# Will this change to a Trainium2 kernel pass its check?

The kernel runs 3 model parts in a row (stable3, qwenmoe, mobilellm) on the 8 cores of one Trainium2 chip. It is written with Tile and Bass and kept as a source tree under src/, which a build step joins into one file. The check builds it, runs it in the instruction-level simulator with the race detector on, and compares the outputs with a reference. The source before the change passes.

## The change

~~~diff
--- a/src/common/consts.py
+++ b/src/common/consts.py
@@ -1,15 +1,15 @@
 import numpy as np
 from concourse import bass
 from concourse.masks import make_identity
-from src.common.base import BF, CORES, F32, P, Buf
+from src.common.base import BF, CORES, F32, P, Bank, Buf
 EPS = 1e-06
 BUFFERS = [
     Buf("c.eye", (P,), BF, "setup", "end"),
     Buf("c.ones", (P,), BF, "setup", "end"),
     Buf("c.who", (4,), F32, "setup", "end"),
     Buf("c.eps", (1,), F32, "setup", "end"),
-    Buf("c.spare", (1,), F32, "setup", "end", 1),
 ]
+BANKS = [Bank("warm", 1, (512,))]
 def who_table():
     table = np.zeros((CORES, P, 4), np.float32)
     table[0::2, :, 0] = 1.0
@@ -22,10 +22,11 @@
     nc.vector.memset(cx.ones[:], 1.0)
     cx.eps = cx.arena.sb("c.eps")
     nc.vector.memset(cx.eps[:], EPS)
-    cx.spare = cx.arena.sb("c.spare")
+def identify(cx):
+    nc = cx.nc
+    cx.pool_id, cx.dve_id = nc.gpsimd.partition_id(), nc.vector.partition_id()
     cx.who = cx.arena.sb("c.who")
     table = nc.inline_tensor(who_table(), name="who_table")
-    cx.pid = nc.scalar.partition_id()
-    nc.scalar.dma_start(out=cx.who[:], in_=table[bass.ds(cx.pid, 1), :, :].rearrange("c p f -> (c p) f"))
+    nc.gpsimd.dma_start(out=cx.who[:], in_=table[bass.ds(cx.pool_id, 1), :, :].rearrange("c p f -> (c p) f"))
     cx.is_even = cx.who[:, 0:1]
 
--- a/src/common/tables.py
+++ b/src/common/tables.py
@@ -1,8 +1,5 @@
-from src.common.base import ACT
-def preload(cx, func):
-    cx.nc.scalar.activation(cx.spare[:], cx.eps[:1], func)
 def silu(cx):
-    preload(cx, ACT.Silu)
+    cx.nc.scalar.preload_act_table_set("silu_and_others")
 def log_exp(cx):
-    preload(cx, ACT.Ln)
+    cx.nc.scalar.preload_act_table_set("natural_log_exp_and_others")
 
--- /dev/null
+++ b/src/common/warm.py
@@ -0,0 +1,5 @@
+def warm(cx, count, columns=128):
+    bank = cx.arena.ps("warm")
+    for _ in range(count):
+        cx.nc.tensor.matmul(bank[:, :columns], cx.eye[:], cx.eye[:, :columns], start=True, stop=True)
+
--- a/src/mobilellm/mlp.py
+++ b/src/mobilellm/mlp.py
@@ -26,7 +26,8 @@
     bank = a.ps("m.down")
     for j in range(J):
         for m in range(M):
-            nc.tensor.matmul(bank[:, j], cx.stream["m.down"][:, m, j::J], cx.m_hid[:, m], start=m == 0, stop=m == M - 1)
+            w = cx.stream["m.down"][:, m, 128 * j : 128 * (j + 1)]
+            nc.tensor.matmul(bank[:, j], w, cx.m_hid[:, m], start=m == 0, stop=m == M - 1)
     cx.stream.retire("m.down")
     cx.m_part = a.sb("m.part")
     nc.vector.tensor_copy(cx.m_part[:], bank[:])
--- a/src/mobilellm/oproj.py
+++ b/src/mobilellm/oproj.py
@@ -6,7 +6,7 @@
     for j in range(J):
         for c in range(6):
             rows = 128 if c < 3 else 64
-            nc.tensor.matmul(bank[:, j], w[:rows, c, j::J], cx.m_mix[:rows, c], start=c == 0, stop=c == 5)
+            nc.tensor.matmul(bank[:, j], w[:rows, c, 128 * j : 128 * (j + 1)], cx.m_mix[:rows, c], start=c == 0, stop=c == 5)
     cx.stream.retire("m.wo")
     cx.x3_part = a.sb("x3.part")
     out = cx.x3_part[:].rearrange("p (j t) -> p j t", t=12)
--- a/src/mobilellm/output.py
+++ b/src/mobilellm/output.py
@@ -6,7 +6,7 @@
     nc = cx.nc
     cx.y2_own = cx.arena.sb("y2.own")
     flat = cx.x3[:].rearrange("p j t -> p (j t)")
-    nc.gpsimd.tensor_copy(cx.y2_own[:], flat[:, bass.ds(nc.gpsimd.partition_id() * 54, 54)])
+    nc.gpsimd.tensor_copy(cx.y2_own[:], flat[:, bass.ds(cx.pool_id * 54, 54)])
 def share(cx):
     part = cx.m_part[:].rearrange("p j t -> p (j t)").rearrange("p (S f) -> p S f", S=8)
     cx.y2_slots = cx.exchange.send("y2.slots", part)
@@ -18,7 +18,7 @@
     cx.y2 = cx.exchange.send("y2", mine[:])[:].rearrange("p S f -> p (S f)").rearrange("p (j t) -> p j t", j=J)
 def rows(cx):
     y = cx.arena.sb("m.y")
-    view = y[:].rearrange("t (p j) -> t j p", j=J)
+    view = y[:].rearrange("t (j p) -> t j p", p=128)
     def place(i, n, bank):
         (cx.nc.scalar.copy if i else cx.nc.vector.tensor_copy)(view[:, i : i + n], bank)
     to_rows(cx, ["m.out0", "m.out3"], [cx.y2[:, j] for j in range(J)], 5, place)
--- a/src/mobilellm/plan.py
+++ b/src/mobilellm/plan.py
@@ -3,24 +3,24 @@
 from src.common.stream import Load, pieces
 from src.mobilellm.config import COUPLES, D, E, G, HID, J, KV, M, Q, ROWS, S, T
 BUFFERS = [
-    Buf("m.g", (2, J), BF, "setup", "m.mlp"),
-    Buf("m.cs", (2, 32), BF, "setup", "prepare"),
+    Buf("m.grows", (128,), BF, "s.norm", "prepare", 2 * J),
+    Buf("m.g", (2, J), BF, "prepare", "m.mlp"),
+    Buf("m.cs", (2, 32), BF, "s.norm", "prepare"),
     Buf("m.rope", (2, 2, 128), BF, "prepare", "m.rotate"),
     Buf("m.roll", (3, 64), BF, "prepare", "prepare"),
     Buf("m.pick", (KV, ROWS), BF, "prepare", "m.newvals", 12),
     Buf("m.qblk", (COUPLES, ROWS), BF, "prepare", "m.scores"),
     Buf("m.kT", (COUPLES, S + 2), BF, "m.keys", "m.scores"),
     Buf("m.own", (J, 12), F32, "m.qkv", "m.oproj"),
-    Buf("m.xg", (J, 12), BF, "m.qkv", "m.newvals"),
-    Buf("m.sq", (J, 12), BF, "m.qkv", "m.newvals"),
-    Buf("m.r", (12,), F32, "m.qkv", "m.newvals"),
-    Buf("m.rcol", (1,), F32, "m.newvals", "m.newvals", 12),
-    Buf("m.qk", (7, 12), BF, "prepare", "m.rotate"),
+    Buf("m.xg", (J, 12), BF, "m.qkv", "m.qkv"),
+    Buf("m.sq", (J, 12), BF, "m.qkv", "m.qkv"),
+    Buf("m.r", (12,), F32, "m.qkv", "m.qkv"),
+    Buf("m.qkv", (9, 12), BF, "prepare", "m.newvals"),
     Buf("m.v", (KV * E,), BF, "m.newvals", "m.newvals", 12),
     Buf("m.vrows", (E,), BF, "m.newvals", "m.values", ROWS),
-    Buf("m.top", (4,), F32, "m.scores", "m.weights", ROWS),
-    Buf("m.exp", (S + 2,), F32, "m.scores", "m.weights", ROWS),
-    Buf("m.prob", (S + 2,), BF, "m.scores", "m.weights", ROWS),
+    Buf("m.top", (4,), F32, "m.softmax", "m.weights", ROWS),
+    Buf("m.exp", (S + 2,), F32, "m.softmax", "m.weights", ROWS),
+    Buf("m.prob", (S + 2,), BF, "m.softmax", "m.weights", ROWS),
     Buf("m.diag", (ROWS,), BF, "m.weights", "m.values", ROWS),
     Buf("m.pT", (2, ROWS), BF, "m.weights", "m.values", 96),
     Buf("m.mix", (6, 12), BF, "m.values", "m.oproj"),
@@ -45,9 +45,9 @@
     Bank("m.kT1", 1, (5, S), BF),
     Bank("m.kT2", 2, (5, S), BF),
     Bank("m.stats", 3, (12,)),
-    Bank("m.rcol", 4, (1,), F32, 12),
-    Bank("m.qk", 2, (7, 12)),
-    Bank("m.v", 5, (KV * E,), F32, 12),
+    Bank("m.gT", 6, (2 * J,), BF),
+    Bank("m.qkv", 2, (9, 12)),
+    Bank("m.v", 5, (KV * E,), BF, 12),
     Bank("m.newk", 1, (2, 12)),
     Bank("m.rope", 3, (6, 12)),
     Bank("m.vrows", 5, (E,), F32, ROWS),
@@ -64,7 +64,7 @@
     Bank("m.out3", 3, (8, 128), BF, T),
 ]
 def _rows(name):
-    return lambda ins: ins[f"mobilellm_{name}"][:, :].rearrange("(p j) f -> p j f", j=J)
+    return lambda ins: ins[f"mobilellm_{name}"][:, :].rearrange("(j p) f -> p j f", p=128)
 def _cache(name, half):
     def source(ins):
         past = ins[f"mobilellm_{name}_past"][6 * half : 6 * half + 6, :, :, :]
--- a/src/mobilellm/prepare.py
+++ b/src/mobilellm/prepare.py
@@ -2,11 +2,16 @@
 from src.mobilellm.config import COUPLES, E, J, KV, ROWS, S, SCALE
 def load(cx):
     nc, a = cx.nc, cx.arena
-    cx.m_g, cx.m_cs = a.sb("m.g"), a.sb("m.cs")
+    cx.m_grows, cx.m_cs = a.sb("m.grows"), a.sb("m.cs")
     for i, name in enumerate(("mobilellm_g_a", "mobilellm_g_m")):
-        nc.gpsimd.dma_start(out=cx.m_g[:, i], in_=cx.ins[name].rearrange("(p j) -> p j", j=J))
+        nc.gpsimd.dma_start(out=cx.m_grows[J * i : J * (i + 1)], in_=cx.ins[name].rearrange("(j p) -> j p", p=128))
     for i, name in enumerate(("mobilellm_cos", "mobilellm_sin")):
         nc.gpsimd.dma_start(out=cx.m_cs[:, i], in_=cx.ins[name][0:1, :].to_broadcast([128, 32]))
+def gains(cx):
+    bank = cx.arena.ps("m.gT")
+    cx.nc.tensor.transpose(bank[:], cx.m_grows[:], cx.eye[: 2 * J, : 2 * J])
+    cx.m_g = cx.arena.sb("m.g")
+    cx.nc.vector.tensor_copy(cx.m_g[:].rearrange("p i j -> p (i j)"), bank[:])
 def rope_matrix(cx):
     nc = cx.nc
     cx.m_rope = cx.arena.sb("m.rope")
@@ -31,9 +36,9 @@
     for kv in range(KV):
         out = cx.m_pick[:, kv].rearrange("b (c k g) -> b c k g", k=KV, g=3)[:, :, kv]
         nc.gpsimd.tensor_copy(out, cx.eye[:12, :12].unsqueeze(2).to_broadcast([12, 12, 3]))
-    cx.m_qblk, cx.m_qk = cx.arena.sb("m.qblk"), cx.arena.sb("m.qk")
+    cx.m_qblk, cx.m_qkv = cx.arena.sb("m.qblk"), cx.arena.sb("m.qkv")
     nc.gpsimd.memset(cx.m_qblk[:], 0.0)
-    nc.gpsimd.memset(cx.m_qk[64:, 5:7], 0.0)
+    nc.gpsimd.memset(cx.m_qkv[64:, 6:9], 0.0)
 def pair(c, half):
     return 3 * c + half if c < 12 else 3 * (c - 12) + 2 + 18 * half
 def keys(cx):
--- a/src/mobilellm/qkv.py
+++ b/src/mobilellm/qkv.py
@@ -1,5 +1,5 @@
 from src.common.base import ACT, ALU
-from src.common.norms import row_rms, rsqrt
+from src.common.norms import row_rms
 from src.common.views import strided
 from src.mobilellm.config import D, E, G, J, KV, ROWS, S
 def tokens(cx):
@@ -9,33 +9,31 @@
     nc.scalar.activation(cx.m_sq[:], cx.x2[:], ACT.Square)
     nc.scalar.copy(cx.m_own[:], cx.x2[:])
 def _weights(cx, m, j):
-    q, k = cx.stream["m.q"][:, j], cx.stream["m.k"][:, j]
-    if m < 4:
-        return q[:, 128 * m : 128 * (m + 1)]
-    return k[:, 0:128] if m == 4 else q[:, 512:576] if m == 5 else k[:, 128:192]
+    name, lo, hi = [*[("q", 128 * i, 128 * i + 128) for i in range(4)], ("k", 0, 128), ("v", 0, 128), ("q", 512, 576), ("k", 128, 192), ("v", 128, 192)][m]
+    return cx.stream[f"m.{name}"][:, j, lo:hi]
 def project(cx):
     nc, a = cx.nc, cx.arena
-    bank, cx.m_r = a.ps("m.qk"), a.sb("m.r")
-    for m in range(7):
-        rows = 128 if m < 5 else 64
+    bank, cx.m_r = a.ps("m.qkv"), a.sb("m.r")
+    for m in range(9):
+        rows = 128 if m < 6 else 64
         for j in range(J):
             nc.tensor.matmul(bank[:rows, m], _weights(cx, m, j), cx.m_xg[:, j], start=j == 0, stop=j == J - 1)
         if m == 0:
             row_rms(cx, cx.m_r[:], a.ps("m.stats")[:], cx.m_sq, J, D)
-    cx.stream.retire("m.q", "m.k")
-    for rows, span in ((128, slice(0, 5)), (64, slice(5, 7))):
+    cx.stream.retire("m.q", "m.k", "m.v")
+    for rows, span in ((128, slice(0, 6)), (64, slice(6, 9))):
         n = span.stop - span.start
         r = cx.m_r[:rows].unsqueeze(1).to_broadcast([rows, n, 12])
-        nc.vector.tensor_tensor(cx.m_qk[:rows, span], bank[:rows, span], r, ALU.mult)
+        nc.vector.tensor_tensor(cx.m_qkv[:rows, span], bank[:rows, span], r, ALU.mult)
 TURNS = [
     (slice(0, 2), 0, slice(0, 3, 2), 0, 0),
     (slice(0, 1), 1, slice(1, 2), 0, 0),
     (slice(1, 3), 1, slice(0, 3, 2), 1, 1),
     (slice(2, 3), 0, slice(1, 2), 1, 1),
-    (slice(3, 6, 2), 0, slice(3, 6, 2), 0, 1),
+    (slice(3, 7, 3), 0, slice(3, 6, 2), 0, 1),
     (slice(3, 4), 1, slice(4, 5), 0, 1),
 ]
-KEY_TURNS = [(slice(4, 5), 0, slice(0, 1), 0, 0), (slice(4, 5), 1, slice(0, 1), 1, 1), (slice(6, 7), 0, slice(1, 2), 0, 1)]
+KEY_TURNS = [(slice(4, 5), 0, slice(0, 1), 0, 0), (slice(4, 5), 1, slice(0, 1), 1, 1), (slice(7, 8), 0, slice(1, 2), 0, 1)]
 def rotate(cx):
     nc, a = cx.nc, cx.arena
     qbank, kbank = a.ps("m.rope"), a.ps("m.newk")
@@ -43,7 +41,7 @@
         for src, half, to, first, last in turns:
             out = slice(64 * first, 64 * last + 64)
             w = cx.m_rope[:, which, half, : out.stop - out.start]
-            nc.tensor.matmul(bank[out, to], w, cx.m_qk[:, src], start=True, stop=True)
+            nc.tensor.matmul(bank[out, to], w, cx.m_qkv[:, src], start=True, stop=True)
     flat, step = cx.m_qblk[:].rearrange("p c r -> p (c r)"), ROWS + KV * G
     nc.scalar.copy(cx.m_kT[:, 0:12, S], kbank[:, 0])
     for half in range(2):
@@ -56,15 +54,10 @@
             nc.vector.tensor_copy(strided(flat[p], base, [[step, n], [1, G]]), src.rearrange("p g b -> p b g"))
 def new_values(cx):
     nc, a = cx.nc, cx.arena
-    rbank, vbank = a.ps("m.rcol"), a.ps("m.v")
-    for j in range(J):
-        nc.tensor.matmul(rbank[:], cx.m_sq[:, j], cx.ones[:, 0:1], start=j == 0, stop=j == J - 1)
-    for j in range(J):
-        nc.tensor.matmul(vbank[:], cx.m_xg[:, j], cx.stream["m.v"][:, j], start=j == 0, stop=j == J - 1)
-    cx.stream.retire("m.v")
-    rcol, v = a.sb("m.rcol"), a.sb("m.v")
-    rsqrt(cx, rcol[:], rbank[:], 1.0 / D, cx.eps[:12])
-    nc.vector.tensor_scalar(v[:], vbank[:], rcol[:], None, ALU.mult)
+    vbank, v = a.ps("m.v"), a.sb("m.v")
+    nc.tensor.transpose(vbank[:, 0:128], cx.m_qkv[:, 5], cx.eye[:])
+    nc.tensor.transpose(vbank[:, 128:192], cx.m_qkv[:64, 8], cx.eye[:64, :64])
+    nc.scalar.copy(v[:], vbank[:])
     bank = a.ps("m.vrows")
     for kv in range(KV):
         nc.tensor.matmul(bank[:], cx.m_pick[:, kv], v[:, E * kv : E * (kv + 1)], start=kv == 0, stop=kv == KV - 1)
--- a/src/qwenmoe/down.py
+++ b/src/qwenmoe/down.py
@@ -1,9 +1,7 @@
 from src.common.evac import spread
 from src.common.matmul import accumulate
-from src.qwenmoe.config import A, EXPERTS, J, NEXT, NEXT_T, ROWS
+from src.qwenmoe.config import A, EXPERTS, J, NEXT_T, ROWS
 PLACES = [("q.y0", 0, 5), ("q.y1", 5, 4), ("q.y2", 9, 4), ("q.y3", 13, 3)]
-def _columns(w, j):
-    return w[:, j:NEXT:A] if j < A else w[:, NEXT + 128 * (j - A) : NEXT + 128 * (j - A + 1)]
 def _jobs(cx, e, c, blocks):
     rows = ROWS[c]
     w = cx.stream[f"q.down{e}{c}"][:rows]
@@ -11,7 +9,7 @@
         for j in range(first, first + n):
             if j in blocks:
                 out, first_of_bank = cx.q_banks[name][:, j - first], e == 0 and c == 0 and j == first
-                yield out, _columns(w, j), cx.q_hid[:rows, e, c], first_of_bank, e == EXPERTS - 1 and c == 2
+                yield out, w[:, 128 * j : 128 * (j + 1)], cx.q_hid[:rows, e, c], first_of_bank, e == EXPERTS - 1 and c == 2
 def down(cx):
     cx.q_banks = {name: cx.arena.ps(name) for name, _, _ in PLACES}
     for e in range(EXPERTS):
--- a/src/qwenmoe/norm.py
+++ b/src/qwenmoe/norm.py
@@ -15,7 +15,7 @@
         nc.tensor.matmul(bank[:, e], cx.q_gates[:, e : e + 1].to_broadcast([T, 128]), cx.eye[:T, :T], start=True, stop=True)
     cx.q_gatesB, cx.q_pick = a.sb("q.gatesB"), a.sb("q.pick")
     nc.vector.tensor_copy(cx.q_gatesB[:], bank[:])
-    nc.gpsimd.tensor_copy(cx.q_pick[:], cx.eye[:T, bass.ds(nc.gpsimd.partition_id() // 2 * 12, 12)])
+    nc.gpsimd.tensor_copy(cx.q_pick[:], cx.eye[:T, bass.ds(cx.pool_id // 2 * 12, 12)])
 def norm(cx):
     nc, a = cx.nc, cx.arena
     cx.q_xg, cx.q_sq = a.sb("q.xg"), a.sb("q.sq")
--- a/src/qwenmoe/output.py
+++ b/src/qwenmoe/output.py
@@ -1,14 +1,15 @@
 from src.common.base import ALU
 from src.common.exchange import fold
 from src.common.transpose import to_rows
-from src.qwenmoe.config import A, J, NEXT, T
+from src.qwenmoe.config import A, J
 def share(cx):
     cx.x2_slots = cx.exchange.send("x2", cx.x2_part[:])
 def take(cx):
     cx.x2 = bank = cx.arena.ps("x2.sum")
     fold(cx, bank[:], cx.x2_slots, last=False)
     for j in range(A):
-        cx.nc.tensor.matmul(bank[:, j], cx.y0[:, j:NEXT:A], cx.q_pick[:], start=False, stop=j == A - 1, skip_group_check=True)
+        block = cx.y0[:, 128 * j : 128 * (j + 1)]
+        cx.nc.tensor.matmul(bank[:, j], block, cx.q_pick[:], start=False, stop=j == A - 1, skip_group_check=True)
 def send_rest(cx):
     cx.y1_slots = cx.exchange.send("y1.slots", cx.q_part[:].rearrange("p (R j) t -> p R (j t)", R=8))
 def sum_rest(cx):
@@ -16,19 +17,12 @@
     bank, mine = a.ps("y1.sum"), a.sb("y1.mine")
     fold(cx, bank[:], cx.y1_slots)
     nc.vector.tensor_copy(mine[:], bank[:])
-    cx.y1 = cx.exchange.send("y1", mine[:])[:].rearrange("p R (j t) -> p (R j) t", t=T)
+    cx.y1 = cx.exchange.send("y1", mine[:])[:].rearrange("p R (j t) -> p (R j) t", j=2)
 def rows(cx):
-    cx.q_y = y = cx.arena.sb("q.y")
-    def view(tile, i, n):
-        if i < A:
-            return tile[:, :NEXT].rearrange("t (p j) -> t j p", j=A)[:, i : i + n]
-        return tile[:, NEXT + 128 * (i - A) : NEXT + 128 * (i - A + n)].rearrange("t (j p) -> t j p", p=128)
+    y = cx.arena.sb("q.y")
     def place(i, n, bank):
-        for lo, hi in ((i, min(i + n, A)), (max(i, A), i + n)):
-            if lo < hi:
-                part = bank[:, lo - i : hi - i]
-                cx.nc.vector.tensor_tensor(view(y, lo, hi - lo), part, view(cx.y0, lo, hi - lo), ALU.add)
+        out, x = (tile[:, 128 * i : 128 * (i + n)].rearrange("t (j p) -> t j p", p=128) for tile in (y, cx.y0))
+        cx.nc.vector.tensor_tensor(out, bank, x, ALU.add)
     to_rows(cx, ["q.out6", "q.out7"], [cx.y1[:, j] for j in range(J)], 8, place)
-def store(cx):
-    cx.nc.sync.dma_start(out=cx.outs[1][:, :], in_=cx.q_y[:])
+    cx.nc.sync.dma_start(out=cx.outs[1][:, :], in_=y[:])
 
--- a/src/qwenmoe/plan.py
+++ b/src/qwenmoe/plan.py
@@ -40,12 +40,12 @@
                 def source(ins, name=name, e=e, half=half):
                     w = ins[f"qwenmoe_w_{name}"][e] if e < ROUTED else ins[f"qwenmoe_w_s{name[0]}"][:, :]
                     return w.rearrange("(p j) f -> p j f", j=J)[:, HALF * half : HALF * (half + 1)]
-                yield Load(f"q.{name}{e}{half}", (HALF, F), pieces(128, HALF, 4, source))
+                yield Load(f"q.{name}{e}{half}", (HALF, F), pieces(128, HALF, 2, source))
 def down_loads():
     for e in range(EXPERTS):
         for c, rows in enumerate(ROWS):
             def source(ins, e=e, c=c, rows=rows):
                 w = ins["qwenmoe_w_down"][e] if e < ROUTED else ins["qwenmoe_w_sd"][:, :]
                 return w[128 * c : 128 * c + rows, :]
-            yield Load(f"q.down{e}{c}", (D,), pieces(rows, D, D // 2, source))
+            yield Load(f"q.down{e}{c}", (D,), pieces(rows, D, D, source))
 
--- a/src/schedule.py
+++ b/src/schedule.py
@@ -4,6 +4,7 @@
 from src.common.arena import Arena
 from src.common.exchange import Exchange
 from src.common.stream import Stream
+from src.common.warm import warm
 from src.mobilellm import attend as m_attend
 from src.mobilellm import mlp as m_mlp
 from src.mobilellm import oproj as m_oproj
@@ -39,12 +40,12 @@
     cx.exchange = Exchange(cx, cx.stack, ROUTES)
 ROUTES = [*s_plan.ROUTES, *q_plan.ROUTES, *m_plan.ROUTES]
 BUFFERS = [*consts.BUFFERS, *s_plan.BUFFERS, *q_plan.BUFFERS, *m_plan.BUFFERS, *(r.buffer() for r in ROUTES)]
-BANKS = [*s_plan.BANKS, *q_plan.BANKS, *m_plan.BANKS]
+BANKS = [*consts.BANKS, *s_plan.BANKS, *q_plan.BANKS, *m_plan.BANKS]
 SCHEDULE = (
-    ("setup", open_exchange, s_norm.load, consts.setup, q_norm.load, m_prepare.load, start_stream, tables.log_exp),
-    ("s.norm", s_norm.norm, tables.silu),
+    ("setup", tables.log_exp, open_exchange, s_norm.load, q_norm.load, consts.setup, start_stream, partial(warm, count=80)),
+    ("s.norm", s_norm.norm, tables.silu, m_prepare.load, consts.identify),
     ("s.gateup", s_gateup.gateup),
-    ("prepare", s_norm.residual, q_norm.prepare, m_prepare.rope_matrix, m_prepare.picks, tables.log_exp),
+    ("prepare", s_norm.residual, q_norm.prepare, m_prepare.gains, m_prepare.rope_matrix, m_prepare.picks, tables.log_exp),
     ("s.down", s_down.down),
     ("x1", s_output.share),
     ("q.norm", q_norm.norm, q_gateup.start, partial(q_gateup.matmuls, name="gate", e=0)),
@@ -52,18 +53,19 @@
     ("q.gateup0", partial(q_gateup.matmuls, name="up", e=0), partial(q_gateup.unit, e=0)),
     ("x1b", s_output.share_rest),
     ("q.gateup1", partial(q_gateup.expert, e=1)),
+    ("q.gateup2", partial(q_gateup.expert, e=2)),
     ("s.out", s_output.rows),
-    ("q.gateup2", partial(q_gateup.expert, e=2)),
     ("q.gateup3", partial(q_gateup.expert, e=3), tables.log_exp),
     ("q.down", q_down.down),
     ("x2", q_output.share),
+    ("q.keep", q_down.keep, q_output.send_rest),
     ("m.keys", m_prepare.keys),
-    ("q.keep", q_down.keep, q_output.send_rest),
     ("x2.take", q_output.take),
     ("m.qkv", m_qkv.tokens, m_qkv.project),
     ("m.rotate", m_qkv.rotate),
-    ("m.scores", m_attend.scores, m_attend.softmax_rows),
+    ("m.scores", m_attend.scores),
     ("m.newvals", m_qkv.new_values),
+    ("m.softmax", m_attend.softmax_rows),
     ("m.weights", m_attend.weights),
     ("m.values", m_attend.values),
     ("m.oproj", m_oproj.oproj),
@@ -72,7 +74,7 @@
     ("x3.take", m_oproj.take),
     ("m.mlp", m_mlp.norm, tables.silu, m_output.own, m_mlp.gateup, m_mlp.down),
     ("m.out", m_output.share),
-    ("y1.rows", q_output.rows, s_output.store, q_output.store),
+    ("y1.rows", s_output.rest_rows, q_output.rows),
     ("m.sum", m_output.total),
     ("m.rows", m_output.rows),
     ("end",),
--- a/src/stable3/norm.py
+++ b/src/stable3/norm.py
@@ -1,11 +1,12 @@
 from concourse import bass
 from src.common.base import ACT, ALU
 from src.common.norms import rsqrt
-from src.stable3.config import A, B, K, NEXT, T
+from src.stable3.config import A, B, D, K, NEXT, T
 def load(cx):
     nc, a = cx.nc, cx.arena
     cx.s_x = a.sb("s.x")
-    nc.sync.dma_start(out=cx.s_x[:], in_=cx.ins["stable3_x"][:, :])
+    for part in (slice(0, 1024), slice(1024, D)):
+        nc.sync.dma_start(out=cx.s_x[:, part], in_=cx.ins["stable3_x"][:, part])
     cx.s_gb = a.sb("s.gb")
     for i, name in enumerate(("stable3_g_m", "stable3_b_m")):
         nc.scalar.dma_start(out=cx.s_gb[:, i], in_=cx.ins[name].rearrange("(p k) -> p k", k=K))
@@ -36,7 +37,7 @@
     nc, a = cx.nc, cx.arena
     own, bank, rest = a.sb("s.own"), a.ps("s.ownT"), a.ps("s.restT")
     blocks = cx.s_x[:, :NEXT].rearrange("t (p j) -> t j p", j=A)
-    nc.gpsimd.tensor_copy(own[:], blocks[:, bass.ds(nc.gpsimd.partition_id() * 2, 2)])
+    nc.gpsimd.tensor_copy(own[:], blocks[:, bass.ds(cx.pool_id * 2, 2)])
     for j in range(B):
         nc.tensor.transpose(rest[:, j], cx.s_x[:, NEXT + 128 * j : NEXT + 128 * (j + 1)], cx.eye[:T, :T])
     for j in range(2):
--- a/src/stable3/output.py
+++ b/src/stable3/output.py
@@ -1,6 +1,5 @@
 from concourse import bass
 from src.common.exchange import fold
-from src.common.transpose import to_rows
 from src.stable3.config import A, B, NEXT, T
 def share(cx):
     nc, a = cx.nc, cx.arena
@@ -16,19 +15,21 @@
     nc, a = cx.nc, cx.arena
     bank, mine = a.ps("x1b.sum"), a.sb("x1b.mine")
     fold(cx, bank[:], cx.x1b_slots)
-    own = cx.s_restT[:, bass.ds(nc.vector.partition_id(), 1)].rearrange("p c t -> p (c t)")
+    own = cx.s_restT[:, bass.ds(cx.dve_id, 1)].rearrange("p c t -> p (c t)")
     nc.vector.tensor_add(mine[:], bank[:], own)
     cx.x1b = cx.exchange.send("x1b", mine[:])[:].rearrange("p (j h) t -> p j (h t)", h=2)
 def rows(cx):
-    cx.y0 = y = cx.arena.sb("s.y")
-    strided = y[:, :NEXT].rearrange("t (p j) -> t j p", j=A)
-    def place(i, n, bank):
-        if i < A:
-            (cx.nc.scalar.copy if i else cx.nc.vector.tensor_copy)(strided[:, i : i + n], bank)
-        else:
-            cx.nc.vector.tensor_copy(y[:, NEXT:].rearrange("t (j p) -> t j p", p=128), bank)
-    blocks = [cx.x1[:, j] for j in range(A)] + [cx.x1b[:, j] for j in range(B)]
-    to_rows(cx, ["s.out6", "s.out7"], blocks, 8, place)
-def store(cx):
+    nc = cx.nc
+    cx.y0 = cx.arena.sb("s.y")
+    for q in range(4):
+        bank = cx.arena.ps(f"s.rows{4 + q % 2}")
+        for j in range(A):
+            nc.tensor.matmul(bank[:, j::A], cx.x1[:, j], cx.eye[:, 32 * q : 32 * (q + 1)], start=True, stop=True)
+        (nc.scalar.copy if q % 2 else nc.vector.tensor_copy)(cx.y0[:, 512 * q : 512 * (q + 1)], bank[:])
+def rest_rows(cx):
+    bank = cx.arena.ps("s.rest")
+    for j in range(B):
+        cx.nc.tensor.transpose(bank[:, j], cx.x1b[:, j], cx.eye[:])
+    cx.nc.vector.tensor_copy(cx.y0[:, NEXT:].rearrange("t (j p) -> t j p", p=128), bank[:])
     cx.nc.sync.dma_start(out=cx.outs[0][:, :], in_=cx.y0[:])
 
--- a/src/stable3/plan.py
+++ b/src/stable3/plan.py
@@ -38,19 +38,20 @@
     Bank("s.yb", 0, (4, T)),
     Bank("x1.sum", 3, (192,)),
     Bank("x1b.sum", 3, (48,)),
-    Bank("s.out6", 6, (8, 128), BF, T),
-    Bank("s.out7", 7, (8, 128), BF, T),
+    Bank("s.rows4", 4, (512,), F32, T),
+    Bank("s.rows5", 5, (512,), F32, T),
+    Bank("s.rest", 7, (B, 128), BF, T),
 ]
 def gate_up_loads():
     for k in range(0, K, STEP):
         for name in ("gate", "up"):
             def source(ins, name=name, k=k):
                 return ins[f"stable3_w_{name}"][:, :].rearrange("(p k) f -> p k f", k=K)[:, k : k + STEP]
-            yield Load(f"s.{name}{k}", (STEP, F), pieces(128, STEP, 2, source))
+            yield Load(f"s.{name}{k}", (STEP, F), pieces(128, STEP, 1, source))
 def down_loads():
     for c in range(CHUNKS):
         rows = 128 if c < FULL else REST
         def source(ins, c=c, rows=rows):
             return ins["stable3_w_down"][128 * c : 128 * c + rows, :]
-        yield Load(f"s.down{c}", (D,), pieces(rows, D, D // 2, source))
+        yield Load(f"s.down{c}", (D,), pieces(rows, D, D, source))
 
~~~

## Review

The diff moves phases in the table of src/schedule.py, adds bank "warm" and changes the lifetimes, given as phase names, of several buffers. Which lines of src define sb, ps, Buf, Bank, and the classes that turn those phase names into addresses?

~~~text
$ grep -rnE 'def (sb|ps|pieces|fold|send|retire|to_rows|spread|accumulate|open_exchange|start_stream|keep|row_rms|rsqrt)\b|^class |Arena\(|partition_id|preload|cx\.spare|cx\.pid' src
src/qwenmoe/down.py:35:def keep(cx):
src/qwenmoe/norm.py:18:    nc.gpsimd.tensor_copy(cx.q_pick[:], cx.eye[:T, bass.ds(nc.gpsimd.partition_id() // 2 * 12, 12)])
src/stable3/norm.py:39:    nc.gpsimd.tensor_copy(own[:], blocks[:, bass.ds(nc.gpsimd.partition_id() * 2, 2)])
src/stable3/output.py:19:    own = cx.s_restT[:, bass.ds(nc.vector.partition_id(), 1)].rearrange("p c t -> p (c t)")
src/mobilellm/output.py:9:    nc.gpsimd.tensor_copy(cx.y2_own[:], flat[:, bass.ds(nc.gpsimd.partition_id() * 54, 54)])
src/schedule.py:24:class Context:
src/schedule.py:36:def start_stream(cx):
src/schedule.py:38:def open_exchange(cx):
src/schedule.py:83:        cx.arena = Arena(tc, cx.stack, BUFFERS, BANKS, [stage for stage, *_ in SCHEDULE])
src/common/transpose.py:1:def to_rows(cx, banks, blocks, per_bank, place):
src/common/base.py:12:class Buf:
src/common/base.py:21:class Bank:
src/common/arena.py:19:class Arena:
src/common/arena.py:31:    def sb(self, name):
src/common/arena.py:36:    def ps(self, name):
src/common/stream.py:4:class Load:
src/common/stream.py:13:def pieces(rows, total, step, source):
src/common/stream.py:17:class Stream:
src/common/stream.py:45:    def retire(self, *names):
src/common/tables.py:2:def preload(cx, func):
src/common/tables.py:3:    cx.nc.scalar.activation(cx.spare[:], cx.eps[:1], func)
src/common/tables.py:5:    preload(cx, ACT.Silu)
src/common/tables.py:7:    preload(cx, ACT.Ln)
src/common/evac.py:1:def spread(cx, jobs):
src/common/consts.py:25:    cx.spare = cx.arena.sb("c.spare")
src/common/consts.py:28:    cx.pid = nc.scalar.partition_id()
src/common/consts.py:29:    nc.scalar.dma_start(out=cx.who[:], in_=table[bass.ds(cx.pid, 1), :, :].rearrange("c p f -> (c p) f"))
src/common/matmul.py:1:def accumulate(cx, jobs):
src/common/exchange.py:2:class Route:
src/common/exchange.py:11:class Exchange:
src/common/exchange.py:18:    def send(self, name, source):
src/common/exchange.py:24:def fold(cx, bank, slots, last=True):
src/common/norms.py:2:def rsqrt(cx, out, mean, scale, eps):
src/common/norms.py:8:def row_rms(cx, out, bank, squares, chunks, width):
src/build.py:43:class Module:
~~~

The grep gave Arena at src/common/arena.py line 19 with sb at 31 and ps at 36, built at src/schedule.py line 83 from BUFFERS, BANKS and the stage names. How does the arena place buffers and banks, and by what does it let two tiles share bytes?

~~~text
$ cat -n src/common/arena.py | sed -n '1,60p'
1	from src.common.base import P
2	RING = 146 * 1024
3	TOTAL = 206 * 1024
4	BANK = 2048
5	def pack(buffers, stages):
6	    at = {s: i for i, s in enumerate(stages)}
7	    life = {b.name: (at[b.born], at[b.dies]) for b in buffers}
8	    placed, where = [], {}
9	    for b in sorted(buffers, key=lambda b: (life[b.name][0] - life[b.name][1], -b.bytes, b.name)):
10	        lo, hi = life[b.name]
11	        start = 0
12	        for off, size, first, last in sorted(placed):
13	            if first <= hi and lo <= last and off < start + b.bytes and start < off + size:
14	                start = off + size
15	        placed.append((start, b.bytes, lo, hi))
16	        where[b.name] = start
17	        assert RING + start + b.bytes <= TOTAL, f"SBUF plan: {b.name} ends at {RING + start + b.bytes}"
18	    return where
19	class Arena:
20	    def __init__(self, tc, stack, buffers, banks, stages):
21	        self.sbuf = stack.enter_context(tc.sbuf_pool(name="arena", bufs=1))
22	        self.psum = stack.enter_context(tc.psum_pool(name="banks", bufs=1))
23	        self.buffers = {b.name: b for b in buffers}
24	        self.banks = {b.name: b for b in banks}
25	        assert len(self.buffers) == len(buffers) and len(self.banks) == len(banks)
26	        self.where = pack(buffers, stages)
27	        self.made = 0
28	    def tag(self, name):
29	        self.made += 1
30	        return f"{name}_{self.made}".replace(".", "_")
31	    def sb(self, name):
32	        b = self.buffers[name]
33	        return self.sbuf.tile([b.parts, *b.shape], b.dtype, offset=RING + self.where[name], name=self.tag(name))
34	    def ring(self, name, shape, dtype, offset, parts=P):
35	        return self.sbuf.tile([parts, *shape], dtype, offset=offset, name=self.tag(name))
36	    def ps(self, name):
37	        b = self.banks[name]
38	        return self.psum.tile([b.parts, *b.shape], b.dtype, offset=b.bank * BANK, name=self.tag(name))
~~~

The function pack in lines 5-18 of arena.py lets two buffers share bytes when their born and dies stages do not meet; banks go to fixed offsets in ps, unchecked there. From the stable3/plan.py hunk: until which stage does s.y live, does the plan give stages for x1b, now that rest_rows reads x1b at y1.rows, and which banks does stable3 hold?

~~~text
$ cat -n src/stable3/plan.py | sed -n '1,60p'
1	from src.common.base import BF, F32, Bank, Buf
2	from src.common.exchange import Route
3	from src.common.stream import Load, pieces
4	from src.stable3.config import A, B, CHUNKS, D, F, FULL, K, REST, STEP, T
5	BUFFERS = [
6	    Buf("s.x", (D,), BF, "setup", "prepare", T),
7	    Buf("s.xn", (D,), BF, "s.norm", "s.norm", T),
8	    Buf("s.stats", (5, 6), F32, "s.norm", "s.norm", T),
9	    Buf("s.moments", (4,), F32, "s.norm", "s.norm", T),
10	    Buf("s.gb", (2, K), BF, "setup", "s.norm"),
11	    Buf("s.gbf", (2, K), F32, "s.norm", "s.norm"),
12	    Buf("s.own", (2, 128), BF, "prepare", "prepare", T),
13	    Buf("s.ownT", (2, T), BF, "prepare", "x1"),
14	    Buf("s.restT", (2 * B, T // 2), BF, "prepare", "x1b"),
15	    Buf("s.hT", (K, T), BF, "s.norm", "s.gateup"),
16	    Buf("s.tmp", (CHUNKS, T), F32, "s.gateup", "s.gateup"),
17	    Buf("s.hid", (CHUNKS, T), BF, "s.gateup", "s.down"),
18	    Buf("s.part", (A, T), BF, "s.down", "x1"),
19	    Buf("x1.mine", (192,), BF, "x1", "x1"),
20	    Buf("s.partb", (B, T), BF, "x1", "q.gateup0"),
21	    Buf("x1b.mine", (48,), BF, "x1b", "s.out"),
22	    Buf("s.y", (D,), BF, "s.out", "y1.rows", T),
23	]
24	ROUTES = [Route("x1.slots", "scatter", 192), Route("x1", "gather", 192), Route("x1b.slots", "scatter", 48), Route("x1b", "gather", 48)]
25	BANKS = [
26	    Bank("s.tr6", 6, (10, T), BF),
27	    Bank("s.tr7", 7, (10, T), BF),
28	    Bank("s.ownT", 4, (2, T), BF),
29	    Bank("s.restT", 5, (B, T), BF),
30	    Bank("s.gate0", 0, (4, T)),
31	    Bank("s.gate1", 1, (3, T)),
32	    Bank("s.up0", 2, (4, T)),
33	    Bank("s.up1", 3, (3, T)),
34	    Bank("s.y0", 4, (4, T)),
35	    Bank("s.y1", 5, (4, T)),
36	    Bank("s.y2", 6, (4, T)),
37	    Bank("s.y3", 7, (4, T)),
38	    Bank("s.yb", 0, (4, T)),
39	    Bank("x1.sum", 3, (192,)),
40	    Bank("x1b.sum", 3, (48,)),
41	    Bank("s.out6", 6, (8, 128), BF, T),
42	    Bank("s.out7", 7, (8, 128), BF, T),
43	]
44	def gate_up_loads():
45	    for k in range(0, K, STEP):
46	        for name in ("gate", "up"):
47	            def source(ins, name=name, k=k):
48	                return ins[f"stable3_w_{name}"][:, :].rearrange("(p k) f -> p k f", k=K)[:, k : k + STEP]
49	            yield Load(f"s.{name}{k}", (STEP, F), pieces(128, STEP, 2, source))
50	def down_loads():
51	    for c in range(CHUNKS):
52	        rows = 128 if c < FULL else REST
53	        def source(ins, c=c, rows=rows):
54	            return ins["stable3_w_down"][128 * c : 128 * c + rows, :]
55	        yield Load(f"s.down{c}", (D,), pieces(rows, D, D // 2, source))
~~~

The hunk in src/qwenmoe/plan.py raises the step of the down pieces from D // 2 to D and lowers that of the gate and up pieces from 4 to 2: what do its buffers, banks and routes hold, and over which stages do they live?

~~~text
$ cat -n src/qwenmoe/plan.py | sed -n '1,60p'
1	from src.common.base import BF, CORES, F32, Bank, Buf
2	from src.common.exchange import Route
3	from src.common.stream import Load, pieces
4	from src.qwenmoe.config import A, D, EXPERTS, F, J, ROUTED, ROWS, T
5	BUFFERS = [
6	    Buf("q.gates", (ROUTED,), BF, "setup", "prepare", T),
7	    Buf("q.g", (J,), BF, "setup", "q.norm"),
8	    Buf("q.gatesB", (ROUTED, T), F32, "prepare", "q.factors"),
9	    Buf("q.xg", (J, T), BF, "q.norm", "q.gateup3"),
10	    Buf("q.sq", (J, T), BF, "q.norm", "q.factors"),
11	    Buf("q.r", (EXPERTS, T), F32, "q.factors", "q.gateup3"),
12	    Buf("q.tmp0", (3, T), F32, "q.gateup0", "q.gateup3"),
13	    Buf("q.tmp1", (3, T), F32, "q.gateup0", "q.gateup3"),
14	    Buf("q.hid", (EXPERTS, 3, T), BF, "q.norm", "q.down"),
15	    Buf("q.pick", (12,), BF, "prepare", "x2", T),
16	    Buf("x2.part", (CORES, A * 12), BF, "q.down", "x2"),
17	    Buf("q.part", (J, T), BF, "q.keep", "y1.sum"),
18	    Buf("y1.mine", (192,), BF, "y1.sum", "y1.rows"),
19	    Buf("q.y", (D,), BF, "y1.rows", "end", T),
20	]
21	ROUTES = [Route("x2", "scatter", A * 12, alone=True), Route("y1.slots", "scatter", 192), Route("y1", "gather", 192)]
22	BANKS = [
23	    Bank("q.gatesB", 6, (ROUTED, T)),
24	    Bank("q.stats", 3, (T,)),
25	    *[Bank(f"q.gu{b}", b, (3, T)) for b in range(3)],
26	    Bank("q.y0", 4, (5, T)),
27	    Bank("q.y1", 5, (4, T)),
28	    Bank("q.y2", 6, (4, T)),
29	    Bank("q.y3", 7, (3, T)),
30	    Bank("x2.sum", 0, (A, 12)),
31	    Bank("y1.sum", 6, (192,)),
32	    Bank("q.out6", 6, (8, 128), BF, T),
33	    Bank("q.out7", 7, (8, 128), BF, T),
34	]
35	HALF = J // 2
36	def gate_up_loads():
37	    for e in range(EXPERTS):
38	        for name in ("gate", "up"):
39	            for half in range(2):
40	                def source(ins, name=name, e=e, half=half):
41	                    w = ins[f"qwenmoe_w_{name}"][e] if e < ROUTED else ins[f"qwenmoe_w_s{name[0]}"][:, :]
42	                    return w.rearrange("(p j) f -> p j f", j=J)[:, HALF * half : HALF * (half + 1)]
43	                yield Load(f"q.{name}{e}{half}", (HALF, F), pieces(128, HALF, 4, source))
44	def down_loads():
45	    for e in range(EXPERTS):
46	        for c, rows in enumerate(ROWS):
47	            def source(ins, e=e, c=c, rows=rows):
48	                w = ins["qwenmoe_w_down"][e] if e < ROUTED else ins["qwenmoe_w_sd"][:, :]
49	                return w[128 * c : 128 * c + rows, :]
50	            yield Load(f"q.down{e}{c}", (D,), pieces(rows, D, D // 2, source))
~~~

stable3/plan.py keeps s.y to y1.rows at line 22 and routes without stages at 24; src/qwenmoe/plan.py line 15 ends q.pick at x2, though take in the diff reads it at x2.take, and line 17 starts q.part at q.keep, which moves. Which stages stand between them, before the change?

~~~text
$ cat -n src/schedule.py | sed -n '22,96p'
22	from src.stable3 import output as s_output
23	from src.stable3 import plan as s_plan
24	class Context:
25	    def __init__(self, tc, ins, outs):
26	        self.tc, self.nc, self.ins, self.outs = tc, tc.nc, ins, outs
27	def loads():
28	    yield from s_plan.gate_up_loads()
29	    yield from s_plan.down_loads()
30	    yield from q_plan.gate_up_loads()
31	    yield from q_plan.down_loads()
32	    yield from m_plan.key_loads()
33	    yield from m_plan.qkv_loads()
34	    yield from m_plan.value_loads()
35	    yield from m_plan.mlp_loads()
36	def start_stream(cx):
37	    cx.stream = Stream(cx, list(loads()))
38	def open_exchange(cx):
39	    cx.exchange = Exchange(cx, cx.stack, ROUTES)
40	ROUTES = [*s_plan.ROUTES, *q_plan.ROUTES, *m_plan.ROUTES]
41	BUFFERS = [*consts.BUFFERS, *s_plan.BUFFERS, *q_plan.BUFFERS, *m_plan.BUFFERS, *(r.buffer() for r in ROUTES)]
42	BANKS = [*s_plan.BANKS, *q_plan.BANKS, *m_plan.BANKS]
43	SCHEDULE = (
44	    ("setup", open_exchange, s_norm.load, consts.setup, q_norm.load, m_prepare.load, start_stream, tables.log_exp),
45	    ("s.norm", s_norm.norm, tables.silu),
46	    ("s.gateup", s_gateup.gateup),
47	    ("prepare", s_norm.residual, q_norm.prepare, m_prepare.rope_matrix, m_prepare.picks, tables.log_exp),
48	    ("s.down", s_down.down),
49	    ("x1", s_output.share),
50	    ("q.norm", q_norm.norm, q_gateup.start, partial(q_gateup.matmuls, name="gate", e=0)),
51	    ("q.factors", q_norm.factors, tables.silu),
52	    ("q.gateup0", partial(q_gateup.matmuls, name="up", e=0), partial(q_gateup.unit, e=0)),
53	    ("x1b", s_output.share_rest),
54	    ("q.gateup1", partial(q_gateup.expert, e=1)),
55	    ("s.out", s_output.rows),
56	    ("q.gateup2", partial(q_gateup.expert, e=2)),
57	    ("q.gateup3", partial(q_gateup.expert, e=3), tables.log_exp),
58	    ("q.down", q_down.down),
59	    ("x2", q_output.share),
60	    ("m.keys", m_prepare.keys),
61	    ("q.keep", q_down.keep, q_output.send_rest),
62	    ("x2.take", q_output.take),
63	    ("m.qkv", m_qkv.tokens, m_qkv.project),
64	    ("m.rotate", m_qkv.rotate),
65	    ("m.scores", m_attend.scores, m_attend.softmax_rows),
66	    ("m.newvals", m_qkv.new_values),
67	    ("m.weights", m_attend.weights),
68	    ("m.values", m_attend.values),
69	    ("m.oproj", m_oproj.oproj),
70	    ("x3", m_oproj.share),
71	    ("y1.sum", q_output.sum_rest),
72	    ("x3.take", m_oproj.take),
73	    ("m.mlp", m_mlp.norm, tables.silu, m_output.own, m_mlp.gateup, m_mlp.down),
74	    ("m.out", m_output.share),
75	    ("y1.rows", q_output.rows, s_output.store, q_output.store),
76	    ("m.sum", m_output.total),
77	    ("m.rows", m_output.rows),
78	    ("end",),
79	)
80	def run(tc, ins, outs):
81	    cx = Context(tc, ins, outs)
82	    with ExitStack() as cx.stack:
83	        cx.arena = Arena(tc, cx.stack, BUFFERS, BANKS, [stage for stage, *_ in SCHEDULE])
84	        cx.stack.enter_context(tc.manual_schedule())
85	        for _, *parts in SCHEDULE:
86	            for part in parts:
87	                part(cx)
~~~

Line 15 of src/qwenmoe/plan.py gives q.pick an end at x2, before x2.take; rest_rows in the diff reads x1b late, and its lifetime is set by Route.buffer. For which stages does exchange.py place the route buffers, and what does fold read?

~~~text
$ cat -n src/common/exchange.py | sed -n '1,45p'
1	from src.common.base import BF, CORES, GROUPS, Buf
2	class Route:
3	    def __init__(self, name, kind, f, alone=False):
4	        self.name, self.kind, self.f, self.alone = name, kind, f, alone
5	    def buffer(self):
6	        return Buf(self.name, (CORES, self.f), BF, "setup", "end")
7	WORDS = {
8	    "scatter": dict(rearrange="R p S f -> S p R f"),
9	    "gather": dict(repeat="R p f -> S p R f"),
10	}
11	class Exchange:
12	    def __init__(self, cx, stack, routes):
13	        self.cx, self.routes = cx, {r.name: (i, r) for i, r in enumerate(routes)}
14	        self.dests = {r.name: cx.arena.sb(r.name) for r in routes}
15	        self.handle = stack.enter_context(
16	            cx.tc.collective(replica_groups=GROUPS, shared_outs=[d[:] for d in self.dests.values()], sems=len(routes))
17	        )
18	    def send(self, name, source):
19	        i, route = self.routes[name]
20	        dest, sem = self.dests[name], self.handle.sems[i]
21	        n = self.handle.remote_dma_broadcast_einops(dest[:], source, remote_sem=sem, **WORDS[route.kind])
22	        self.handle.wait_inc(sem, n, acquire=[dest[:]], block_collective=route.alone)
23	        return dest
24	def fold(cx, bank, slots, last=True):
25	    for r in range(CORES):
26	        cx.nc.tensor.matmul(bank, cx.eye[:], slots[:, r], start=r == 0, stop=last and r == CORES - 1, skip_group_check=not last)
~~~

Line 15 of src/qwenmoe/plan.py ends q.pick at x2 while take reads it at x2.take, so whatever is born after x2 could lie on it. From the hunk in mobilellm/plan.py: what are the buffers and sizes there, chiefly those born at m.keys or later?

~~~text
$ cat -n src/mobilellm/plan.py | sed -n '1,80p'
1	from src.common.base import BF, F32, Bank, Buf
2	from src.common.exchange import Route
3	from src.common.stream import Load, pieces
4	from src.mobilellm.config import COUPLES, D, E, G, HID, J, KV, M, Q, ROWS, S, T
5	BUFFERS = [
6	    Buf("m.g", (2, J), BF, "setup", "m.mlp"),
7	    Buf("m.cs", (2, 32), BF, "setup", "prepare"),
8	    Buf("m.rope", (2, 2, 128), BF, "prepare", "m.rotate"),
9	    Buf("m.roll", (3, 64), BF, "prepare", "prepare"),
10	    Buf("m.pick", (KV, ROWS), BF, "prepare", "m.newvals", 12),
11	    Buf("m.qblk", (COUPLES, ROWS), BF, "prepare", "m.scores"),
12	    Buf("m.kT", (COUPLES, S + 2), BF, "m.keys", "m.scores"),
13	    Buf("m.own", (J, 12), F32, "m.qkv", "m.oproj"),
14	    Buf("m.xg", (J, 12), BF, "m.qkv", "m.newvals"),
15	    Buf("m.sq", (J, 12), BF, "m.qkv", "m.newvals"),
16	    Buf("m.r", (12,), F32, "m.qkv", "m.newvals"),
17	    Buf("m.rcol", (1,), F32, "m.newvals", "m.newvals", 12),
18	    Buf("m.qk", (7, 12), BF, "prepare", "m.rotate"),
19	    Buf("m.v", (KV * E,), BF, "m.newvals", "m.newvals", 12),
20	    Buf("m.vrows", (E,), BF, "m.newvals", "m.values", ROWS),
21	    Buf("m.top", (4,), F32, "m.scores", "m.weights", ROWS),
22	    Buf("m.exp", (S + 2,), F32, "m.scores", "m.weights", ROWS),
23	    Buf("m.prob", (S + 2,), BF, "m.scores", "m.weights", ROWS),
24	    Buf("m.diag", (ROWS,), BF, "m.weights", "m.values", ROWS),
25	    Buf("m.pT", (2, ROWS), BF, "m.weights", "m.values", 96),
26	    Buf("m.mix", (6, 12), BF, "m.values", "m.oproj"),
27	    Buf("x3.part", (J * 12,), BF, "m.oproj", "x3"),
28	    Buf("x3", (J, T), F32, "x3.take", "m.out"),
29	    Buf("m.xg3", (J, T), BF, "m.mlp", "m.mlp"),
30	    Buf("m.sq3", (J, T), BF, "m.mlp", "m.mlp"),
31	    Buf("m.r3", (T,), F32, "m.mlp", "m.mlp"),
32	    Buf("m.tmp", (M, T), F32, "m.mlp", "m.mlp"),
33	    Buf("m.hid", (M, T), BF, "m.mlp", "m.mlp"),
34	    Buf("m.part", (J, T), BF, "m.mlp", "m.sum"),
35	    Buf("y2.own", (J * 6,), F32, "m.mlp", "m.sum"),
36	    Buf("y2.mine", (J * 6,), BF, "m.sum", "m.rows"),
37	    Buf("m.y", (D,), BF, "m.rows", "end", T),
38	]
39	ROUTES = [
40	    Route("x3.slots", "gather", J * 12, alone=True),
41	    Route("y2.slots", "scatter", J * 6, alone=True),
42	    Route("y2", "gather", J * 6),
43	]
44	BANKS = [
45	    Bank("m.kT1", 1, (5, S), BF),
46	    Bank("m.kT2", 2, (5, S), BF),
47	    Bank("m.stats", 3, (12,)),
48	    Bank("m.rcol", 4, (1,), F32, 12),
49	    Bank("m.qk", 2, (7, 12)),
50	    Bank("m.v", 5, (KV * E,), F32, 12),
51	    Bank("m.newk", 1, (2, 12)),
52	    Bank("m.rope", 3, (6, 12)),
53	    Bank("m.vrows", 5, (E,), F32, ROWS),
54	    Bank("m.scores", 4, (S + 2,), F32, ROWS),
55	    Bank("m.pT", 3, (2, ROWS), BF, 96),
56	    Bank("m.mix", 0, (ROWS,)),
57	    Bank("m.o", 5, (J, 12)),
58	    Bank("m.stats3", 3, (T,)),
59	    Bank("m.gate", 1, (M, T)),
60	    Bank("m.up", 2, (M, T)),
61	    Bank("m.down", 4, (J, T)),
62	    Bank("y2.sum", 5, (J * 6,)),
63	    Bank("m.out0", 0, (8, 128), BF, T),
64	    Bank("m.out3", 3, (8, 128), BF, T),
65	]
66	def _rows(name):
67	    return lambda ins: ins[f"mobilellm_{name}"][:, :].rearrange("(p j) f -> p j f", j=J)
68	def _cache(name, half):
69	    def source(ins):
70	        past = ins[f"mobilellm_{name}_past"][6 * half : 6 * half + 6, :, :, :]
71	        return past.rearrange("b k (p i) e -> p (b k) (i e)", i=2)
72	    return source
73	def _o(kv):
74	    return lambda ins: ins["mobilellm_w_o"][:, :].rearrange("(k g e) d -> k e g d", k=KV, g=G)[kv]
75	def key_loads():
76	    for half in range(2):
77	        yield Load(f"m.keys{half}", (6 * KV, 2 * E), pieces(96, 6 * KV, 9, _cache("k", half)))
78	def qkv_loads():
79	    yield Load("m.q", (J, Q), pieces(128, J, 3, _rows("w_q")))
80	    yield Load("m.k", (J, KV * E), pieces(128, J, 9, _rows("w_k")))
~~~

Schedule lines 59-62 put x2, m.keys, q.keep, x2.take, so q.pick is packed dead before take reads it; exchange.py line 6 keeps routes from setup to end, closing x1b. Which constants and which byte rule give the sizes that decide what the packer lays on q.pick?

~~~text
$ grep -rnE '^[A-Z][A-Z_0-9a-z, ]* = [^\[{(]*$|^[A-Z, _0-9]+ = [0-9(]|def bytes|prod\(|return .*(shape|size)|^    (shape|parts|born|dies|bank|dtype)\b' src
src/qwenmoe/gateup.py:8:    bank = cx.q_gu[name] = cx.arena.ps(f"q.gu{cx.q_turn % 3}")
src/qwenmoe/norm.py:13:    bank = a.ps("q.gatesB")
src/qwenmoe/config.py:1:T, D, EPS = 96, 2048, 1e-06
src/qwenmoe/config.py:2:J = D // 128
src/qwenmoe/config.py:3:ROUTED, F = 3, 704 // 2
src/qwenmoe/config.py:4:EXPERTS = ROUTED + 1
src/qwenmoe/config.py:6:NEXT_T, NEXT = 48, 1152
src/qwenmoe/config.py:7:A = NEXT // 128
src/qwenmoe/config.py:8:B = J - A
src/qwenmoe/config.py:9:ALL, PAIR = ("core_a", "core_b", "hbm"), ("core_a", "core_b")
src/qwenmoe/output.py:16:    bank, mine = a.ps("y1.sum"), a.sb("y1.mine")
src/qwenmoe/plan.py:35:HALF = J // 2
src/stable3/config.py:1:T, D, EPS = 96, 2560, 1e-06
src/stable3/config.py:2:K = D // 128
src/stable3/config.py:3:F = 6912 // 8
src/stable3/config.py:5:CHUNKS = FULL + 1
src/stable3/config.py:7:NEXT = 2048
src/stable3/config.py:9:STEP = 4
src/stable3/config.py:10:ALL = ("core_a", "core_b", "hbm")
src/stable3/output.py:8:    bank, mine = a.ps("x1.sum"), a.sb("x1.mine")
src/stable3/output.py:17:    bank, mine = a.ps("x1b.sum"), a.sb("x1b.mine")
src/mobilellm/config.py:1:T, D, EPS = 48, 1152, 1e-06
src/mobilellm/config.py:2:J = D // 128
src/mobilellm/config.py:3:B, KV, G, E, S = 12, 3, 3, 64, 192
src/mobilellm/config.py:4:ROWS = B * KV * G
src/mobilellm/config.py:5:COUPLES = 18
src/mobilellm/config.py:6:Q = KV * G * E
src/mobilellm/config.py:7:HID = 3072 // 8
src/mobilellm/config.py:8:M = HID // 128
src/mobilellm/config.py:9:SCALE = 0.125
src/mobilellm/config.py:10:ALL, PAIR = ("core_a", "core_b", "hbm"), ("core_a", "core_b")
src/mobilellm/output.py:15:    bank, mine = a.ps("y2.sum"), a.sb("y2.mine")
src/mobilellm/mlp.py:12:    bank = cx.arena.ps(f"m.{name}")
src/mobilellm/mlp.py:26:    bank = a.ps("m.down")
src/mobilellm/attend.py:5:    bank = cx.arena.ps("m.scores")
src/mobilellm/attend.py:23:    bank, pT = a.ps("m.mix"), cx.m_pT
src/mobilellm/qkv.py:18:    bank, cx.m_r = a.ps("m.qk"), a.sb("m.r")
src/mobilellm/qkv.py:68:    bank = a.ps("m.vrows")
src/mobilellm/oproj.py:5:    bank, w = a.ps("m.o"), cx.stream["m.wo"]
src/schedule.py:43:SCHEDULE = (
(63 lines in all)
~~~

Sizes came, the byte rule did not. By stages q.part (16-28, 12 long) and q.pick (3-15, 12 long) both land right after m.rope, at one offset. Hazards: q.part against q.pick, banks m.kT1/m.kT2, engine order of keep, keys, take, and m.top's birth. What writes q.part and empties the key banks?

~~~text
$ grep -rnE 'jobs|spread|def key|def pair|in range\(4\)|q_part|q_pick|q_banks|m_kT|m\.kT|m\.top|def keep|x2_part|x2\.part|def scores|def softmax_rows' src
src/qwenmoe/down.py:1:from src.common.evac import spread
src/qwenmoe/down.py:7:def _jobs(cx, e, c, blocks):
src/qwenmoe/down.py:13:                out, first_of_bank = cx.q_banks[name][:, j - first], e == 0 and c == 0 and j == first
src/qwenmoe/down.py:16:    cx.q_banks = {name: cx.arena.ps(name) for name, _, _ in PLACES}
src/qwenmoe/down.py:20:                accumulate(cx, _jobs(cx, e, c, range(A)))
src/qwenmoe/down.py:22:                accumulate(cx, _jobs(cx, e, c, range(A, J)))
src/qwenmoe/down.py:24:                accumulate(cx, _jobs(cx, e, c, range(J)))
src/qwenmoe/down.py:27:    part = cx.arena.sb("x2.part")
src/qwenmoe/down.py:29:    spread(cx, [
src/qwenmoe/down.py:30:        (view[:, :, h, first : first + n], cx.q_banks[name][:, :, :NEXT_T].rearrange("p j (s t) -> p s j t", s=4))
src/qwenmoe/down.py:34:    cx.x2_part = part
src/qwenmoe/down.py:35:def keep(cx):
src/qwenmoe/down.py:36:    cx.q_part = cx.arena.sb("q.part")
src/qwenmoe/down.py:37:    spread(cx, [(cx.q_part[:, first : first + n], cx.q_banks[name][:]) for name, first, n in PLACES])
src/qwenmoe/norm.py:16:    cx.q_gatesB, cx.q_pick = a.sb("q.gatesB"), a.sb("q.pick")
src/qwenmoe/norm.py:18:    nc.gpsimd.tensor_copy(cx.q_pick[:], cx.eye[:T, bass.ds(nc.gpsimd.partition_id() // 2 * 12, 12)])
src/qwenmoe/output.py:6:    cx.x2_slots = cx.exchange.send("x2", cx.x2_part[:])
src/qwenmoe/output.py:11:        cx.nc.tensor.matmul(bank[:, j], cx.y0[:, j:NEXT:A], cx.q_pick[:], start=False, stop=j == A - 1, skip_group_check=True)
src/qwenmoe/output.py:13:    cx.y1_slots = cx.exchange.send("y1.slots", cx.q_part[:].rearrange("p (R j) t -> p R (j t)", R=8))
src/qwenmoe/plan.py:16:    Buf("x2.part", (CORES, A * 12), BF, "q.down", "x2"),
src/stable3/down.py:1:from src.common.evac import spread
src/stable3/down.py:6:def _jobs(cx, c, banks, blocks):
src/stable3/down.py:15:    banks, rest = [a.ps(f"s.y{i}") for i in range(4)], [a.ps("s.yb")]
src/stable3/down.py:17:        accumulate(cx, _jobs(cx, c, banks, range(A)))
src/stable3/down.py:18:        accumulate(cx, _jobs(cx, c, rest, range(A, A + B)))
src/stable3/down.py:21:    spread(cx, [(cx.s_part[:, 4 * i : 4 * i + 4], bank[:]) for i, bank in enumerate(banks)])
src/mobilellm/plan.py:12:    Buf("m.kT", (COUPLES, S + 2), BF, "m.keys", "m.scores"),
src/mobilellm/plan.py:21:    Buf("m.top", (4,), F32, "m.scores", "m.weights", ROWS),
src/mobilellm/plan.py:45:    Bank("m.kT1", 1, (5, S), BF),
src/mobilellm/plan.py:46:    Bank("m.kT2", 2, (5, S), BF),
src/mobilellm/plan.py:75:def key_loads():
src/mobilellm/prepare.py:37:def pair(c, half):
src/mobilellm/prepare.py:39:def keys(cx):
src/mobilellm/prepare.py:41:    cx.m_kT = a.sb("m.kT")
src/mobilellm/prepare.py:46:        bank = a.ps(f"m.kT{1 + turn % 2}")
src/mobilellm/prepare.py:54:        copy(cx.m_kT[:, group[0] : group[0] + 3, :S], bank[:, :3])
src/mobilellm/attend.py:4:def scores(cx):
src/mobilellm/attend.py:7:        cx.nc.tensor.matmul(bank[:, : S + 1], cx.m_qblk[:, c], cx.m_kT[:, c, : S + 1], start=c == 0, stop=c == COUPLES - 1)
src/mobilellm/attend.py:9:def softmax_rows(cx):
src/mobilellm/attend.py:11:    cx.m_prob, cx.m_exp, cx.m_top = a.sb("m.prob"), a.sb("m.exp"), a.sb("m.top")
(46 lines in all)
~~~

q.part is filled by spread (down.py line 37), whose engines those lines do not show; key banks m.kT1/m.kT2 alternate by turn and a chosen copy fills m.kT (prepare.py 46, 54). attend.py line 11 makes m.top in softmax_rows, closing its birth. How many turns run in keys, and on which engine does each copy run?

~~~text
$ cat -n src/mobilellm/prepare.py | sed -n '36,60p'
36	    nc.gpsimd.memset(cx.m_qk[64:, 5:7], 0.0)
37	def pair(c, half):
38	    return 3 * c + half if c < 12 else 3 * (c - 12) + 2 + 18 * half
39	def keys(cx):
40	    nc, a = cx.nc, cx.arena
41	    cx.m_kT = a.sb("m.kT")
42	    raws = [cx.stream[f"m.keys{h}"][:96] for h in range(2)]
43	    order = [*range(6), *range(6, 18)]
44	    for turn, c0 in enumerate(range(0, COUPLES, 3)):
45	        group = order[c0 : c0 + 3]
46	        bank = a.ps(f"m.kT{1 + turn % 2}")
47	        for n, c in enumerate(group):
48	            for half in range(2):
49	                block = pair(c, half)
50	                for i in range(2):
51	                    out = bank[64 * half : 64 * half + 64, n, 96 * i : 96 * (i + 1)]
52	                    nc.tensor.transpose(out, raws[block // 18][:, block % 18, E * i : E * (i + 1)], cx.eye[:96, :96])
53	        copy = nc.scalar.copy if turn % 2 else nc.vector.tensor_copy
54	        copy(cx.m_kT[:, group[0] : group[0] + 3, :S], bank[:, :3])
55	    cx.stream.retire("m.keys0", "m.keys1")
~~~

keys makes six turns on two banks, copies alternating nc.vector and nc.scalar (prepare.py lines 44-54), so turn 2 on the tensor engine needs the vector copy of turn 0 and turn 3 the scalar one. Following the call in keep: on which engine does spread put each of the four q.part copies?

~~~text
$ cat -n src/common/evac.py | sed -n '1,20p'
1	def spread(cx, jobs):
2	    for i, (out, bank) in enumerate(jobs):
3	        if i % 2:
4	            cx.nc.scalar.copy(out, bank)
5	        else:
6	            cx.nc.vector.tensor_copy(out, bank)
~~~

spread puts even jobs on nc.vector and odd on nc.scalar, so the first q.part copy and the turn 0 key copy share the vector queue. arena.sb passes a fixed offset to sbuf.tile: when such a tile overlaps an older one still read later, do the pages say the new writer waits for that later reader, and is program order kept?

~~~text
$ grep -rnE '([Oo]verlap|same (slot|offset|bytes|address)|offset=|manual_schedule|[Dd]eadlock|last (use|read|access)|[Rr]eleas).{0,200}' docs
(library or docs, not printed)
~~~

The docs result did not settle the rule for overlapping offset tiles. The remaining inference rests on the old order passing with the same overlap. Does the changed order of q.keep before m.keys close a circle of waits between the tensor and vector engines?

## Verdict

1. The change moves q.keep ahead of m.keys; x2.take still follows both.
2. plan.py:15 ends q.pick at x2, yet take (output.py:11) reads it at x2.take. q.part begins at q.keep (line 17). arena.py:5-18 sees no shared stage. Before and after, both tiles must clear the same long-lived stack (routes, constants, m.g, s.y, m.pick, m.qk or m.qkv, m.qblk, m.rope), so both start at one offset.
3. The old kernel passes with that overlap, so q.part's first writer likely waits for take's matmuls. The old key copies stood ahead of keep, so that wait ended.
4. Now keep's first copy is on nc.vector (evac.py:6) and stands ahead of the key copies. It waits for take on nc.tensor. Take stands behind the transposes of keys. Turn 2 reuses bank m.kT1 (prepare.py:44-46) and needs the nc.vector copy of turn 0 (53-54), queued behind keep. schedule.py:84 opens manual_schedule, so emitted order likely stands. The circle closes: deadlock.
5. Closed: x1b lives to the end (exchange.py:6); s.y reaches y1.rows (stable3/plan.py:22); m.top is made in softmax_rows (attend.py:11), at its new birth.
6. Open, weighed lower: Tile's rule for overlapping tiles, preload_act_table_set's names, the registers held from partition_id, bank reuse by warm and gains, and the changed sizes of the load pieces with their queues.

Forecast: deadlock.

## The check

~~~text
tile_stack_stable3_qwenmoe_mobilellm.py: 36 modules, 1099 lines
E   concourse.bass_interp.DeadlockException: Deadlock detected!
E   Tile q_part_144_1917 (needed by I-1919, InstTensorCopy from src/common/evac.py:4) is waiting for a slot of tag 'offset=180096 bytes=3072 bufs=1 align_bytes=32' of pool 'arena' (bufs=1); live tiles on the bytes of that tag's free slots: q_pick_79_860.
E   Tile m_kT1_148_1953 (needed by I-1954, InstMatmult from src/mobilellm/prepare.py:57) is waiting for a slot of tag 'offset=2048 bytes=2048 bufs=1 align_bytes=32' of pool 'banks' (bufs=1); all of that tag's slots are held by m_kT1_146_1925.
E   If the tiles on a line above must be live at the same time, raise bufs= for their tag or give some of them another tag.
E   If tiles on the same bytes must be live at the same time, give one of them other bytes, for example with offset= or a larger ring window.
Core 0 deadlocked waiting for tile slot q_part_144_1917 (space=SB, bytes=393216, tag=Some("offset=180096 bytes=3072 bufs=1 align_bytes=32_arena_95")) in I-1919
Core 0 deadlocked waiting for tile slot q_part_144_1917 (space=SB, bytes=393216, tag=Some("offset=180096 bytes=3072 bufs=1 align_bytes=32_arena_95")) in I-1918
Core 0 deadlocked waiting for tile slot m_kT1_148_1953 (space=PSUM, bytes=262144, tag=Some("offset=2048 bytes=2048 bufs=1 align_bytes=32_banks_98")) in I-1954
(cores stuck: [0]; every core's waits and its program are in check.log)
1 failed
~~~

## Finding the cause

The build answered yes: q_part waits for the slot of q_pick at offset 180096 and m_kT1 for its earlier tile, the circle that was forecast. Which lines use q.pick now, in what stage is the last of them, and how does Buf round the bytes that arena.py stacks?

~~~text
$ grep -rnE 'q_pick|q\.pick|"x2|def bytes|// 32|\* 32|align|"q\.keep"|"m\.keys"' src
src/qwenmoe/down.py:25:    part = cx.arena.sb("x2.part")
src/qwenmoe/norm.py:16:    cx.q_gatesB, cx.q_pick = a.sb("q.gatesB"), a.sb("q.pick")
src/qwenmoe/norm.py:18:    nc.gpsimd.tensor_copy(cx.q_pick[:], cx.eye[:T, bass.ds(cx.pool_id // 2 * 12, 12)])
src/qwenmoe/output.py:6:    cx.x2_slots = cx.exchange.send("x2", cx.x2_part[:])
src/qwenmoe/output.py:8:    cx.x2 = bank = cx.arena.ps("x2.sum")
src/qwenmoe/output.py:12:        cx.nc.tensor.matmul(bank[:, j], block, cx.q_pick[:], start=False, stop=j == A - 1, skip_group_check=True)
src/qwenmoe/plan.py:15:    Buf("q.pick", (12,), BF, "prepare", "x2", T),
src/qwenmoe/plan.py:16:    Buf("x2.part", (CORES, A * 12), BF, "q.down", "x2"),
src/qwenmoe/plan.py:17:    Buf("q.part", (J, T), BF, "q.keep", "y1.sum"),
src/qwenmoe/plan.py:21:ROUTES = [Route("x2", "scatter", A * 12, alone=True), Route("y1.slots", "scatter", 192), Route("y1", "gather", 192)]
src/qwenmoe/plan.py:30:    Bank("x2.sum", 0, (A, 12)),
src/mobilellm/plan.py:13:    Buf("m.kT", (COUPLES, S + 2), BF, "m.keys", "m.scores"),
src/schedule.py:60:    ("x2", q_output.share),
src/schedule.py:61:    ("q.keep", q_down.keep, q_output.send_rest),
src/schedule.py:62:    ("m.keys", m_prepare.keys),
src/schedule.py:63:    ("x2.take", q_output.take),
src/common/base.py:16:    def bytes(self):
src/common/base.py:20:        return -(-n // 32) * 32
src/common/stream.py:8:    def bytes(self):
src/common/stream.py:12:        return -(-n // 32) * 32
~~~

Those lines show the last use of q.pick at src/qwenmoe/output.py line 12, in take, run at x2.take (schedule.py line 63), while plan.py line 15 ends it at x2; base.py line 20 rounds sizes to 32 bytes. Does a true end stage for q.pick remove the circle of waits?

The scheduler names q_part, waiting for the bytes at offset 180096 held by q_pick, and the second m_kT1, waiting for the first. src/qwenmoe/plan.py line 15 ends q.pick at x2, but take reads it at x2.take (output.py line 12); line 17 starts q.part at q.keep. arena.py lines 5-18 therefore lays both on one offset. The copies of q.part (evac.py lines 4 and 6) wait for take's matmuls on the tensor engine. Those stand behind the transposes of keys, and turn 2 of keys needs bank m.kT1, emptied by a vector copy queued behind q.part's copies. The wrong stage was harmless while keys preceded keep; the swap at schedule.py lines 61-62 set it off.

~~~diff
--- a/src/qwenmoe/plan.py
+++ b/src/qwenmoe/plan.py
@@ -12,7 +12,7 @@
     Buf("q.tmp0", (3, T), F32, "q.gateup0", "q.gateup3"),
     Buf("q.tmp1", (3, T), F32, "q.gateup0", "q.gateup3"),
     Buf("q.hid", (EXPERTS, 3, T), BF, "q.norm", "q.down"),
-    Buf("q.pick", (12,), BF, "prepare", "x2", T),
+    Buf("q.pick", (12,), BF, "prepare", "x2.take", T),
     Buf("x2.part", (CORES, A * 12), BF, "q.down", "x2"),
     Buf("q.part", (J, T), BF, "q.keep", "y1.sum"),
     Buf("y1.mine", (192,), BF, "y1.sum", "y1.rows"),
~~~

The packer should give q.pick and q.part separate bytes, so q.part's copies should no longer wait for take, and the key banks should be emptied in turn. The build likely finishes and the check likely passes; a later fault in another part of the change remains possible.

~~~text
tile_stack_stable3_qwenmoe_mobilellm.py: 36 modules, 1099 lines
Relative error of output 0 in the simulator: 3.004e-03
Relative error of output 1 in the simulator: 4.558e-03
Relative error of output 2 in the simulator: 5.898e-03
1 passed
~~~

## Why

src/qwenmoe/plan.py line 15 ended q.pick at x2, although take reads it at x2.take. The packer in arena.py could therefore lay q.part on its bytes, and the changed build reported q_part waiting at offset 180096 for q_pick. The change put q.keep before m.keys. The copies into q.part then waited for take, whose matmuls follow the transposes of keys; the second use of bank m.kT1 there needed a vector copy queued after q.part's first copy. Tile's scheduler reported this deadlock at the build. Ending q.pick at x2.take, with the new order kept, passed. No run isolates the swap from the rest of the change.

With q.pick's end declared before its last read, keep ahead of keys failed and keys ahead of keep passed; with the end declared at x2.take, keep ahead of keys passed.

Read before the verdict: src/common/arena.py:1-60, src/stable3/plan.py:1-60, src/qwenmoe/plan.py:1-60, src/schedule.py:22-96, src/common/exchange.py:1-45, src/mobilellm/plan.py:1-80, src/mobilellm/prepare.py:36-60, src/common/evac.py:1-20.
